# Will this change to a Trainium2 kernel pass its check?

The kernel runs 3 model parts in a row (whispe, codegen350, persimmon) on the 8 cores of one Trainium2 chip. It is written with Tile and Bass and kept as a source tree under src/, which a build step joins into one file. The check builds it, runs it in the instruction-level simulator with the race detector on, and compares the outputs with a reference. The source before the change passes.

## The change

~~~diff
--- a/src/common/consts.py
+++ b/src/common/consts.py
@@ -3,7 +3,7 @@
 MASKED = -1e30
 class Consts:
     def __init__(self, env, pool):
-        nc = env.nc
+        nc, self.pool = env.nc, pool
         self.ident = pool.tile([P, P], BF16, name="ident")
         make_identity(nc, self.ident[:])
         self.mask = pool.tile([P, P], BF16, name="causal")
--- a/src/common/fold.py
+++ b/src/common/fold.py
@@ -12,11 +12,14 @@
         else:
             env.nc.vector.tensor_scalar(w[:, kt, :], w[:, kt, :], gain[:, kt : kt + 1], None, op0=ALU.mult)
         yield
-def fold_twice(env, w, gain):
-    nc, half = env.nc, w.shape[1] // 2
+def scale_high(env, w, gain):
+    half = w.shape[1] // 2
+    for kt in range(half, 2 * half):
+        env.nc.gpsimd.tensor_scalar(w[:, kt, :], w[:, kt, :], gain[:, kt : kt + 1], 1.0, op0=ALU.mult, op1=ALU.mult)
+        yield
+def add_high(env, w, gain):
+    half = w.shape[1] // 2
     for kt in range(half):
-        low, high = w[:, kt, :], w[:, kt + half, :]
-        nc.scalar.mul(high, high, gain[:, kt + half : kt + half + 1])
-        nc.vector.scalar_tensor_tensor(low, low, gain[:, kt : kt + 1], high, op0=ALU.mult, op1=ALU.add)
+        env.nc.vector.scalar_tensor_tensor(w[:, kt, :], w[:, kt, :], gain[:, kt : kt + 1], w[:, kt + half, :], op0=ALU.mult, op1=ALU.add)
         yield
 
--- a/src/common/norms.py
+++ b/src/common/norms.py
@@ -1,5 +1,4 @@
 from src.common.env import ACT, ALU, BF16, F32, P
-from src.common.rsqrt import rsqrt
 CHUNK = 512
 def row_moments(env, pool, mv, x):
     nc = env.nc
@@ -29,10 +28,19 @@
     for t in range(tiles):
         nc.tensor.matmul(sums[:, 1, :], env.consts.ones[:], sq[:, t, :], start=t == 0, stop=t == tiles - 1)
     yield
-    h = rsqrt(env, pool, sums[:, 1, :], 1.0 / dim, eps)
+    std, scale = (pool.tile([P, n], F32, name=f"lc_{k}", bufs=1) for k in ("std", "scale"))
+    nc.scalar.activation(std[:], sums[:, 1, :], ACT.Sqrt, bias=eps_tile(env, pool, eps), scale=1.0 / dim)
+    nc.vector.reciprocal(scale[:], std[:])
     for first, out in outs.items():
         part = slice(first, first + out.shape[2])
-        scale = h[:, part].unsqueeze(1).broadcast_to(list(out.shape))
-        nc.vector.scalar_tensor_tensor(out, c[:, :, part], -2.0, scale, op0=ALU.mult, op1=ALU.mult)
+        nc.vector.tensor_tensor(out, c[:, :, part], scale[:, part].unsqueeze(1).broadcast_to(list(out.shape)), op=ALU.mult)
         sent(first)
+def eps_tile(env, pool, eps):
+    if not hasattr(env.consts, "eps"):
+        env.consts.eps = {}
+    if eps not in env.consts.eps:
+        tile = env.consts.pool.tile([P, 1], F32, name="eps")
+        env.nc.gpsimd.memset(tile[:], eps)
+        env.consts.eps[eps] = tile
+    return env.consts.eps[eps][:]
 
--- a/src/common/rsqrt.py
+++ b/src/common/rsqrt.py
@@ -1,23 +1,4 @@
-from src.common.env import ALU, F32, U32
-MAGIC = 0x5F3759DF
-STEPS = 3
-def rsqrt(env, pool, total, scale, eps):
-    nc = env.nc
-    shape = list(total.shape)
-    v, g, h, t = (pool.tile(shape, F32, name=f"rs_{n}", bufs=1) for n in "vght")
-    bits = pool.tile(shape, U32, name="rs_bits", bufs=1)
-    nc.vector.tensor_scalar(v[:], total, scale, eps, op0=ALU.mult, op1=ALU.add)
-    nc.vector.tensor_single_scalar(bits[:], v[:].bitcast(U32), 1, op=ALU.logical_shift_right)
-    nc.vector.tensor_scalar(bits[:], bits[:], -1.0, float(MAGIC), op0=ALU.mult, op1=ALU.add)
-    y = bits[:].bitcast(F32)
-    nc.vector.tensor_tensor(g[:], v[:], y, op=ALU.mult)
-    nc.vector.tensor_scalar(h[:], y, 0.5, None, op0=ALU.mult)
-    for step in range(STEPS):
-        nc.vector.tensor_tensor(t[:], g[:], h[:], op=ALU.mult)
-        if step < STEPS - 1:
-            nc.vector.scalar_tensor_tensor(g[:], t[:], 1.5, g[:], op0=ALU.subtract, op1=ALU.mult)
-        nc.vector.scalar_tensor_tensor(h[:], t[:], 1.5, h[:], op0=ALU.subtract, op1=ALU.mult)
-    return h
+from src.common.env import ALU
 def rsqrt_pool(env, out, var, eps, power):
     nc = env.nc
     nc.gpsimd.tensor_scalar(out, var, eps, 1.0, op0=ALU.add, op1=ALU.mult)
--- a/src/common/softmax.py
+++ b/src/common/softmax.py
@@ -1,8 +1,8 @@
 from src.common.env import ACT, ALU, AXIS, BF16, F32, P
 CHUNK = 512
 class Unit:
-    def __init__(self, q, k, v, head, head_dim, qt, keys, causal, out):
-        self.q, self.k, self.v, self.qt, self.keys, self.causal, self.out = q, k, v, qt, keys, causal, out
+    def __init__(self, q, k, v, head, head_dim, qt, keys, causal, out, urgent=False):
+        self.q, self.k, self.v, self.qt, self.keys, self.causal, self.out, self.urgent = q, k, v, qt, keys, causal, out, urgent
         self.e = slice(head * head_dim, (head + 1) * head_dim)
         self.tiles = keys // P
 class Pipeline:
@@ -40,19 +40,29 @@
         for rt in range(u.tiles):
             self.env.nc.tensor.matmul(u.out()[u.e, :], u.v[:, rt, u.e], u.pt[:, rt, :], start=rt == 0, stop=rt == u.tiles - 1)
     def run(self, units, after, warm=None):
-        n = len(units)
+        n, late = len(units), []
         for i in range(-2, n + 1):
             if i + 2 < n:
                 self.score(units[i + 2])
-            self.env.consts.warm(self.env, (warm or {}).get(i, 0), self.turns.next())
+            if i < 1:
+                self._warm(warm, i)
             if 0 <= i + 1 < n:
                 self.exp(units[i + 1])
             if 0 <= i < n:
                 self.divide(units[i])
+            for u in late:
+                after(u)
+            late = []
             if 0 <= i < n:
                 self.turn(units[i])
             if 0 <= i - 1:
                 self.mix(units[i - 1])
-                after(units[i - 1])
+                late = [units[i - 1]]
+            if late and (late[0].urgent or i == n):
+                after(late.pop())
+            if i > 0:
+                self._warm(warm, i)
             yield i
+    def _warm(self, warm, i):
+        self.env.consts.warm(self.env, (warm or {}).get(i, 0), self.turns.next())
 
--- a/src/persimmon/setup.py
+++ b/src/persimmon/setup.py
@@ -1,5 +1,5 @@
 from src.common.env import ALU, BF16, F32, P
-from src.common.fold import fold_bias, fold_twice
+from src.common.fold import add_high, fold_bias, scale_high
 from src.common.vectors import load_rows, turn_rows
 from src.persimmon import config as C
 class State:
@@ -23,8 +23,10 @@
     yield from fold_bias(env, ps, st.w_up, st.cols.exact("b_m"))
     st.b_up = const.tile([P, C.HT], F32, name="p_b_up")
     env.nc.vector.tensor_tensor(st.b_up[:], ps[:], st.cols.col("b_up"), op=ALU.add)
-    yield
-    yield from fold_twice(env, st.w_up, st.cols.col("g_m"))
+def scale(env, st):
+    return scale_high(env, st.w_up, st.cols.col("g_m"))
+def add(env, st):
+    return add_high(env, st.w_up, st.cols.col("g_m"))
 def place(env, st):
     a = env.arena
     st.hid = a.place("p.hid", [P, C.HT, C.TOKENS], BF16)
--- a/src/schedule.py
+++ b/src/schedule.py
@@ -29,7 +29,7 @@
         env.consts.warm(env, 26)
         att = whispe_front(env, const, pool, w)
         w_setup.place_hidden(env, w)
-        whispe_attention(env, const, pool, w, c, p, att)
+        whispe_attention(env, const, pool, w, c, att)
         whispe_mlp(env, const, pool, w, c, p)
         codegen(env, const, pool, w, c, p)
         persimmon(env, w, c, p)
@@ -70,41 +70,38 @@
     project.values(2)
     project.turned("q", 2)
     return att
-def whispe_attention(env, const, pool, w, c, p, att):
-    warm = env.consts.warm
+def whispe_attention(env, const, pool, w, c, att):
     fold = w_setup.fold(env, w, const)
-    p_fold = p_setup.fold(env, p, const)
     play((att, 2), fold)
     for _ in range(8):
         play(att, fold)
     c_setup.widen(env, c)
-    p_setup.turn(env, p, const)
     merge = w_merge.merge(env, w, pool, 0)
     play(merge, (att, 2))
-    for _ in range(8):
-        play(p_fold)
-        warm(env, 1, 5)
-    drain(merge)
-    play(p_fold, att, (p_fold, 3), att)
-    c_setup.turn(env, c, const)
-    drain(p_fold, att, fold)
+    drain(merge, att, fold)
+    env.consts.warm(env, 4, 5)
 def whispe_mlp(env, const, pool, w, c, p):
     fold = c_setup.fold(env, c, const)
-    play((fold, 14))
     merge = w_merge.merge(env, w, pool, 1)
     up = w_mlp.up(env, w, 1)
-    play(merge, up, (fold, 3), merge, up, merge, (fold, 3), up, merge, up)
-    weave(w_mlp.up(env, w, 0), fold)
-    drain(fold, w_mlp.down(env, w, 1, part(env, 0)), w_mlp.down(env, w, 0, part(env, 1)))
+    play(merge, up, merge, up, merge, up, merge, up)
+    c_setup.turn(env, c, const)
+    weave(w_mlp.up(env, w, 0), chain(fold))
+    play((fold, 4))
+    for b in (1, 0):
+        for _ in w_mlp.down(env, w, b, part(env, 1 - b)):
+            play((fold, 2))
+    p_setup.turn(env, p, const)
+    drain(fold)
     c_setup.place(env, c)
     finish = w_mlp.Finish(env, w, 0, 6)
-    up = w_mlp.up(env, w, 2)
+    up, p_fold = w_mlp.up(env, w, 2), p_setup.fold(env, p, const)
     play(up, up)
     finish.take(1, True)
-    play(up, up)
+    play(up, up, (p_fold, 4))
     finish.take(0, False)
     finish.write()
-    drain(c_norm.norm_in(env, c, pool, w.y0, 7), w_mlp.down(env, w, 2, part(env, 0)))
+    drain(c_norm.norm_in(env, c, pool, w.y0, 7), w_mlp.down(env, w, 2, part(env, 0)), p_fold, p_setup.scale(env, p))
 def codegen(env, const, pool, w, c, p):
     project = c_qkv.Project(env, c, pool)
     drain(project.run(1), c_mlp.up(env, c, 1))
@@ -115,9 +112,12 @@
     down = [c_mlp.Down(env, c, b, part(env, b)) for b in (0, 1)]
     weave(c_attention.attention(env, c, pool, 1), down[1].mlp())
     drain(down[1].attention())
-    drain(project.queries(0))
+    add = p_setup.add(env, p)
+    queries = project.queries(0)
+    play(queries, (add, 2))
+    drain(queries)
     att = c_attention.attention(env, c, pool, 0)
-    play((att, 3))
+    play((att, 2), add, att)
     c_mlp.finish(env, c, w.y0, 1, 7)
     p_setup.place(env, p)
     y1 = c.y1[:, :, 32:64]
@@ -128,7 +128,7 @@
     play(norm, att)
     drain(norm)
     p_finish.send_residual(env, p, y1)
-    drain(att, up, down[0].mlp())
+    drain(att, add, up, down[0].mlp())
     last = w_mlp.Finish(env, w, 1, 3)
     last.take(2, True)
     last.write()
--- a/src/whispe/attention.py
+++ b/src/whispe/attention.py
@@ -9,7 +9,7 @@
     units, banks, left = [], {}, [4, 2]
     for qt in order:
         for h in range(C.HEADS_HERE):
-            units.append(Unit(st.q, st.k, st.v, h, C.HEAD_DIM, qt, C.TOKENS, False, lambda qt=qt: mixed(qt)))
+            units.append(Unit(st.q, st.k, st.v, h, C.HEAD_DIM, qt, C.TOKENS, False, lambda qt=qt: mixed(qt), h and qt in (order[3], order[-1])))
     def mixed(qt):
         if qt not in banks:
             banks[qt] = a.bank(6, [P, P], F32, "w_m")
@@ -23,5 +23,5 @@
         left[g] -= 1
         if not left[g]:
             env.exchange.scatter(box.mix[g][:], st.mix[g][:].rearrange("p s i -> p (s i)"))
-    return pipe.run(units, after, {-1: 3, 0: 5, **{i: 2 for i in range(1, 12)}})
+    return pipe.run(units, after, {-1: 3, 0: 5, 1: 2, 2: 2, **{i: 1 for i in range(3, 12)}})
 
~~~

## Review

The diff splits fold_twice into scale_high and add_high and moves the persimmon turn and fold to later points of src/schedule.py. How does the schedule before the change order these steps, and which steps stand between them?

~~~text
$ cat -n src/schedule.py | sed -n '1,80p'
1	from src.codegen350 import attention as c_attention
2	from src.codegen350 import mlp as c_mlp
3	from src.codegen350 import norm_in as c_norm
4	from src.codegen350 import qkv as c_qkv
5	from src.codegen350 import setup as c_setup
6	from src.common.env import BF16, P, RANKS
7	from src.common.exchange import Exchange
8	from src.common.order import chain, drain, play, weave
9	from src.common.stream import Stream
10	from src.common.vectors import BiasRows
11	from src.persimmon import finish as p_finish
12	from src.persimmon import mlp as p_mlp
13	from src.persimmon import norm_in as p_norm
14	from src.persimmon import setup as p_setup
15	from src.whispe import attention as w_attention
16	from src.whispe import merge as w_merge
17	from src.whispe import mlp as w_mlp
18	from src.whispe import norm_in as w_norm
19	from src.whispe import qkv as w_qkv
20	from src.whispe import setup as w_setup
21	def run(env, stack, const, pool):
22	    env.stream, env.bias = Stream(env), BiasRows(env, const, 1024)
23	    w, c, p = w_setup.load(env, const), c_setup.load_small(env, const), p_setup.load_small(env, const)
24	    c_setup.load(env, c)
25	    p_setup.load(env, p, "w_up")
26	    env.exchange = Exchange(env, stack, 24)
27	    w_setup.place(env, w)
28	    with env.tc.manual_schedule():
29	        env.consts.warm(env, 26)
30	        att = whispe_front(env, const, pool, w)
31	        w_setup.place_hidden(env, w)
32	        whispe_attention(env, const, pool, w, c, p, att)
33	        whispe_mlp(env, const, pool, w, c, p)
34	        codegen(env, const, pool, w, c, p)
35	        persimmon(env, w, c, p)
36	def part(env, n):
37	    return env.arena.place(f"part{n % 2}", [P, RANKS, 256], BF16)
38	def whispe_front(env, const, pool, w):
39	    norm, project, warm = w_norm.NormIn(env, w, pool), w_qkv.Project(env, w), env.consts.warm
40	    w_setup.turn_gains(env, w, const)
41	    norm.moments(0)
42	    norm.normalize(0)
43	    norm.moments(1)
44	    norm.normalize(1)
45	    for tt in (2, 3, 4):
46	        norm.moments(tt)
47	    norm.turn(0, 2)
48	    warm(env, 2)
49	    norm.affine(0)
50	    w_setup.turn(env, w, const)
51	    norm.normalize(2)
52	    norm.normalize(3)
53	    norm.moments(5)
54	    project.turned("k", 0)
55	    project.turned("q", 0)
56	    project.values(0)
57	    norm.turn(1, 2)
58	    norm.affine(1)
59	    norm.normalize(4)
60	    norm.normalize(5)
61	    project.turned("k", 1)
62	    project.turned("q", 1)
63	    project.values(1)
64	    norm.turn(2, 2)
65	    warm(env, 3)
66	    norm.affine(2)
67	    project.turned("k", 2)
68	    att = w_attention.attention(env, w, pool, (2, 3, 0, 1, 4, 5))
69	    play(att)
70	    project.values(2)
71	    project.turned("q", 2)
72	    return att
73	def whispe_attention(env, const, pool, w, c, p, att):
74	    warm = env.consts.warm
75	    fold = w_setup.fold(env, w, const)
76	    p_fold = p_setup.fold(env, p, const)
77	    play((att, 2), fold)
78	    for _ in range(8):
79	        play(att, fold)
80	    c_setup.widen(env, c)
~~~

Line 69 plays the first attention step in whispe_front, and line 76 creates the persimmon fold in whispe_attention before the further attention steps; the run up to project.queries is still unread. The diff edits src/persimmon/setup.py. What do its turn, fold and place read and write, and does the bias fold need the raw w_up?

~~~text
$ cat -n src/persimmon/setup.py | sed -n '1,60p'
1	from src.common.env import ALU, BF16, F32, P
2	from src.common.fold import fold_bias, fold_twice
3	from src.common.vectors import load_rows, turn_rows
4	from src.persimmon import config as C
5	class State:
6	    pass
7	def load_small(env, const):
8	    st = State()
9	    w = lambda n: env.ins["persimmon_" + n]
10	    sec = env.stream.section("persimmon_small")
11	    st.rows, st.spans = load_rows(const, sec, {k: w(k) for k in ("g_m", "b_m", "b_up")}, "p", None)
12	    env.bias.add_load(sec, "p.b_down", w("b_down"), None)
13	    sec.issue()
14	    return st
15	def load(env, st, name, behind=None):
16	    sec = env.stream.section(f"persimmon_{name}")
17	    setattr(st, name, sec.weight(f"p.{name}", env.ins["persimmon_" + name], 8))
18	    sec.issue(behind=behind)
19	def turn(env, st, const):
20	    st.cols = turn_rows(env, const, env.arena.bank(3, [P, 128], BF16, "cols"), st.rows, st.spans, "p")
21	def fold(env, st, const):
22	    ps = env.arena.bank(3, [P, C.HT], F32, "fold")
23	    yield from fold_bias(env, ps, st.w_up, st.cols.exact("b_m"))
24	    st.b_up = const.tile([P, C.HT], F32, name="p_b_up")
25	    env.nc.vector.tensor_tensor(st.b_up[:], ps[:], st.cols.col("b_up"), op=ALU.add)
26	    yield
27	    yield from fold_twice(env, st.w_up, st.cols.col("g_m"))
28	def place(env, st):
29	    a = env.arena
30	    st.hid = a.place("p.hid", [P, C.HT, C.TOKENS], BF16)
31	    st.xn_own = a.place("p.xn_own", [P, C.KH, C.BLOCK], BF16)
32	    st.twice = a.place("p.twice", [P, 2, C.KH, C.BLOCK], BF16)
33	    st.x_flat = a.place("p.x_flat", [P, 2, C.TOKENS], BF16)
34	    st.y2 = a.place("p.y2", [P, C.TT, C.COLS], BF16)
~~~

Lines 19 to 27 show that cols and the bias fold both take bank 3, that the bias fold takes st.w_up, and that in the old code fold_twice follows it. Bank sharing is one hazard, and the order of bias fold and scaling another. Grounds: env.arena.bank in those lines. What does the arena do when a bank is taken again while an earlier holder is in use?

~~~text
$ cat -n src/common/arena.py | sed -n '1,75p'
1	from concourse import mybir
2	BANK, FLOAT32 = 2048, mybir.dt.float32
3	BLOCKS = range(3)
4	def _row(base, *items):
5	    out = {}
6	    for name, size in items:
7	        out[name] = (base, size)
8	        base += size
9	    return out
10	def _end(row):
11	    return max(a + n for a, n in row.values())
12	_W1 = _row(0, ("w.w_k", 2048), ("w.w_q", 2048), ("w.w_v", 2048), ("w.w_o", 16384), ("w.w_up", 8192), ("w.w_down", 8192))
13	_W2 = _row(_end(_W1), ("c.w_kqv", 6144), ("c.w_o", 2048), ("c.w_up", 8192), ("c.w_down", 8192))
14	_W3 = _row(_end(_W2), ("p.w_up", 32768), ("p.w_down", 32768))
15	_HID = _row(0, *[(f"w.hid{b}", 2048) for b in BLOCKS])
16	_P_ACT = _row(_W1["w.w_o"][0], ("p.hid", 4096), ("p.xn_own", 512), ("p.twice", 1024))
17	_IN = _row(_end(_W3), ("in.mix0", 1024), ("in.mix1", 512), *[(f"in.h{b}", 4096) for b in BLOCKS], *[(f"in.parts{b}", 4096) for b in BLOCKS], ("in.cols", 1024))
18	_FRONT = _row(_end(_IN), *[(f"w.x{t}", 2048) for t in range(6)], ("w.q", 1536), ("w.k", 1536), ("w.v", 1536), ("w.h", 12288))
19	_SOFT = _row(_end(_IN), *[(f"w.p{i}", 1536) for i in BLOCKS], *[(f"w.pt{i}", 1536) for i in BLOCKS])
20	_C_ACT = _row(_end(_IN), ("c.h_own", 1024), ("c.q", 1024), ("c.k", 1024), ("c.v", 1024), ("c.mix", 1024), ("c.hid", 4096),
21	              *[(f"c.p{i}", 1024) for i in range(2)], *[(f"c.pt{i}", 1024) for i in range(2)], ("c.y1", 1024))
22	_TABLES = _row(_FRONT["w.h"][0], ("c.wide", 2048))
23	_PART = _row(_FRONT["w.h"][0], ("part0", 4096), ("part1", 4096), ("w.rows", 2048), ("c.rows", 2048))
24	_BACK = _row(_end(_FRONT), ("w.mix0", 1024), ("w.mix1", 512), ("w.x1", 3072), *[(f"w.h2_own{b}", 512) for b in BLOCKS], ("w.y0", 1536), ("w.own", 2048))
25	_P_BACK = _row(_end(_FRONT), ("p.x_flat", 1024), ("p.y2", 1024), ("p.pos0", 1024), ("p.pos1", 1024))
26	PLAN = {**_W1, **_W2, **_W3, **_HID, **_P_ACT, **_IN, **_FRONT, **_SOFT, **_C_ACT, **_TABLES, **_PART, **_BACK, **_P_BACK}
27	class Arena:
28	    def __init__(self, env, stack):
29	        self.sbuf = stack.enter_context(env.tc.tile_pool(name="arena", bufs=1))
30	        self.psum = stack.enter_context(env.tc.psum_pool(name="banks", bufs=1))
31	    def place(self, name, shape, dtype):
32	        at, size = PLAN[name]
33	        n = {"bfloat16": 2, "float32": 4}[dtype.name]
34	        for d in shape[1:]:
35	            n *= d
36	        assert n <= size, (name, n, size)
37	        return self.sbuf.tile(list(shape), dtype, name=name.replace(".", "_"), offset=at)
38	    def bank(self, first, shape, dtype, name):
39	        return self.psum.tile(list(shape), dtype, name=name, tag=f"bank{first}_{name}", offset=first * BANK)
40	class Banks:
41	    def __init__(self, arena, firsts, name):
42	        self.arena, self.firsts, self.name, self.n = arena, firsts, name, 0
43	    def next(self):
44	        return self.firsts[self.n % len(self.firsts)]
45	    def take(self, shape, dtype):
46	        first = self.next()
47	        self.n += 1
48	        return self.arena.bank(first, shape, dtype, self.name)
49	class Ring:
50	    def __init__(self, arena, names):
51	        self.arena, self.names, self.n = arena, names, 0
52	    def take(self, shape, dtype):
53	        self.n += 1
54	        return self.arena.place(self.names[(self.n - 1) % len(self.names)], shape, dtype)
~~~

The arena itself adds no guard: it places tiles at fixed offsets, and lines 22 and 23 start c.wide and part0 at the same offset, that of w.h. The changed order plays the codegen fold between w_mlp.down steps. Does src/codegen350/setup.py read c.wide in that fold, and which banks does it hold?

~~~text
$ cat -n src/codegen350/setup.py | sed -n '1,75p'
1	from src.common.consts import make_pair_swap
2	from src.common.env import ALU, BF16, F32, P
3	from src.common.fold import fold_bias, fold_gain
4	from src.common.vectors import load_rows, turn_rows
5	from src.codegen350 import config as C
6	class State:
7	    pass
8	def load_small(env, const):
9	    st = State()
10	    w = lambda n: env.ins["codegen350_" + n]
11	    sec = env.stream.section("codegen_small")
12	    st.rows, st.spans = load_rows(const, sec, {k: w(k) for k in ("g_a", "b_a", "b_up")}, "c", None)
13	    env.bias.add_load(sec, "c.b_down", w("b_down"), None)
14	    st.tables = {}
15	    for n in ("cos", "sin"):
16	        st.tables[n] = const.tile([P, C.TT, C.ROTATED // 2], BF16, name=f"{n}_rows")
17	        sec.add(st.tables[n], st.tables[n][:], w(n).rearrange("(t p) j -> p t j", p=P), None)
18	    sec.issue()
19	    return st
20	def load(env, st):
21	    w = lambda n: env.ins["codegen350_" + n]
22	    sec = env.stream.section("codegen")
23	    st.w_kqv = env.arena.place("c.w_kqv", [P, C.KT, 3 * P], BF16)
24	    src = lambda n: w(n).rearrange("(t p) n -> p t n", p=P)
25	    sec.group(st.w_kqv, [(st.w_kqv[:, :, n * P : (n + 1) * P], src(f"w_{x}")) for n, x in enumerate("kqv")])
26	    for n, pieces in (("w_up", 4), ("w_o", 1), ("w_down", 4)):
27	        setattr(st, n, sec.weight(f"c.{n}", w(n), pieces))
28	    sec.issue()
29	def widen(env, st):
30	    nc = env.nc
31	    st.wide = env.arena.place("c.wide", [P, 2, C.TT, P], BF16)
32	    for n, rest in enumerate((1.0, 0.0)):
33	        wide, rows = st.wide[:, n, :, :], st.tables[("cos", "sin")[n]]
34	        nc.gpsimd.memset(wide, rest)
35	        for h in range(C.HEADS_HERE):
36	            pair = wide[:, :, h * C.HEAD_DIM : h * C.HEAD_DIM + C.ROTATED].rearrange("p t (j two) -> p t j two", two=2)
37	            for two in range(2):
38	                nc.gpsimd.tensor_copy(pair[:, :, :, two], rows[:])
39	def turn(env, st, const):
40	    nc = env.nc
41	    st.cols = turn_rows(env, const, env.arena.bank(3, [P, 128], BF16, "cols"), st.rows, st.spans, "c")
42	    st.cos, st.sin = (const.tile([P, C.TOKENS], BF16, name=f"c_{n}") for n in ("cos", "sin"))
43	    for n, table in enumerate((st.cos, st.sin)):
44	        turned = env.arena.bank(3, [P, C.TT, P], BF16, "table")
45	        for t in range(C.TT):
46	            nc.tensor.transpose(turned[:, t, :], st.wide[:, n, t, :], env.consts.ident[:])
47	        nc.scalar.copy(table[:], turned[:].rearrange("p t q -> p (t q)"))
48	    st.swap = make_pair_swap(env, const, env.consts.ident, C.HEADS_HERE, C.HEAD_DIM, C.ROTATED)
49	def fold(env, st, const):
50	    ps = env.arena.bank(3, [P, 3 + C.HT], F32, "fold")
51	    yield from fold_bias(env, ps[:, :3], st.w_kqv, st.cols.exact("b_a"))
52	    yield from fold_bias(env, ps[:, 3:], st.w_up, st.cols.exact("b_a"))
53	    st.bias = const.tile([P, 3 + C.HT], F32, name="c_bias")
54	    env.nc.vector.tensor_copy(st.bias[:, :3], ps[:, :3])
55	    env.nc.vector.tensor_scalar(st.bias[:, 1:2], ps[:, 1:2], C.SCALE, None, op0=ALU.mult)
56	    env.nc.vector.tensor_tensor(st.bias[:, 3:], ps[:, 3:], st.cols.col("b_up"), op=ALU.add)
57	    yield
58	    yield from fold_gain(env, st.w_kqv, st.cols.col("g_a"))
59	    yield from fold_gain(env, st.w_up, st.cols.col("g_a"))
60	def place(env, st):
61	    a = env.arena
62	    st.h_own = a.place("c.h_own", [P, C.BLOCKS, C.KT, C.BLOCK], BF16)
63	    st.q, st.k, st.mix = (a.place(f"c.{n}", [P, C.TOKENS], BF16) for n in ("q", "k", "mix"))
64	    st.v = a.place("c.v", [P, C.TT, P], BF16)
65	    st.hid = a.place("c.hid", [P, C.HT, C.TOKENS], BF16)
66	    st.y1 = a.place("c.y1", [P, C.KT, C.OWN], BF16)
~~~

The first schedule read stopped inside whispe_attention, with its remaining steps unseen. Which steps come after c_setup.widen up to persimmon, and what do queries, attention and persimmon have ahead of them?

~~~text
$ cat -n src/schedule.py | sed -n '80,155p'
80	    c_setup.widen(env, c)
81	    p_setup.turn(env, p, const)
82	    merge = w_merge.merge(env, w, pool, 0)
83	    play(merge, (att, 2))
84	    for _ in range(8):
85	        play(p_fold)
86	        warm(env, 1, 5)
87	    drain(merge)
88	    play(p_fold, att, (p_fold, 3), att)
89	    c_setup.turn(env, c, const)
90	    drain(p_fold, att, fold)
91	def whispe_mlp(env, const, pool, w, c, p):
92	    fold = c_setup.fold(env, c, const)
93	    play((fold, 14))
94	    merge = w_merge.merge(env, w, pool, 1)
95	    up = w_mlp.up(env, w, 1)
96	    play(merge, up, (fold, 3), merge, up, merge, (fold, 3), up, merge, up)
97	    weave(w_mlp.up(env, w, 0), fold)
98	    drain(fold, w_mlp.down(env, w, 1, part(env, 0)), w_mlp.down(env, w, 0, part(env, 1)))
99	    c_setup.place(env, c)
100	    finish = w_mlp.Finish(env, w, 0, 6)
101	    up = w_mlp.up(env, w, 2)
102	    play(up, up)
103	    finish.take(1, True)
104	    play(up, up)
105	    finish.take(0, False)
106	    finish.write()
107	    drain(c_norm.norm_in(env, c, pool, w.y0, 7), w_mlp.down(env, w, 2, part(env, 0)))
108	def codegen(env, const, pool, w, c, p):
109	    project = c_qkv.Project(env, c, pool)
110	    drain(project.run(1), c_mlp.up(env, c, 1))
111	    keys = project.run(0, False)
112	    play(keys)
113	    p_setup.load(env, p, "w_down", project.last)
114	    drain(keys)
115	    down = [c_mlp.Down(env, c, b, part(env, b)) for b in (0, 1)]
116	    weave(c_attention.attention(env, c, pool, 1), down[1].mlp())
117	    drain(down[1].attention())
118	    drain(project.queries(0))
119	    att = c_attention.attention(env, c, pool, 0)
120	    play((att, 3))
121	    c_mlp.finish(env, c, w.y0, 1, 7)
122	    p_setup.place(env, p)
123	    y1 = c.y1[:, :, 32:64]
124	    norm = p_norm.norm_in(env, p, pool, y1, 6)
125	    play(norm)
126	    play(att)
127	    up = c_mlp.up(env, c, 0)
128	    play(norm, att)
129	    drain(norm)
130	    p_finish.send_residual(env, p, y1)
131	    drain(att, up, down[0].mlp())
132	    last = w_mlp.Finish(env, w, 1, 3)
133	    last.take(2, True)
134	    last.write()
135	    drain(down[0].attention())
136	def persimmon(env, w, c, p):
137	    drain(p_mlp.up(env, p))
138	    w_mlp.rows_out(env, w, 7)
139	    p_finish.take_residual(env, p)
140	    down = p_mlp.down(env, p, 0)
141	    play((down, 2))
142	    c_mlp.finish(env, c, w.y0, 0, 6)
143	    play(down)
144	    c_mlp.rows_out(env, c, 7)
145	    drain(down, p_mlp.down(env, p, 1))
146	    finish = [p_finish.Finish(env, p, tt, 2 + tt) for tt in range(2)]
147	    env.consts.warm(env, 6, 7)
148	    finish[0].take()
149	    env.consts.warm(env, 8, 7)
150	    finish[1].take()
~~~

Answered: the codegen fold holds bank 3 and does not name c.wide; turn reads c.wide at line 46, and the changed order calls it before part is placed. Now open: bank 3 under w_mlp.up, w_mlp.down and Finish, which the changed order mixes with both folds. Which banks, tiles and engines does src/whispe/mlp.py take?

~~~text
$ cat -n src/whispe/mlp.py | sed -n '1,75p'
1	from src.common.arena import Banks
2	from src.common.env import ACT, ALU, BF16, F32, P, RANKS
3	from src.common.mlp import Partial, hidden, total
4	from src.whispe import config as C
5	def up(env, st, b, banks=(0, 1)):
6	    def gelu(t, ps):
7	        env.nc.scalar.activation(st.hid[b][:, t, :], ps, ACT.Gelu_apprx_tanh, bias=st.b_up[:, t : t + 1])
8	    return hidden(env, Banks(env.arena, banks, "w_up"), st.w_up, lambda kt: env.exchange.inbox.h[b][:, :, kt, :], C.HT, gelu)
9	def down(env, st, b, part, banks=(2, 3, 4, 5)):
10	    terms = [(st.w_down[:, ht, :], st.hid[b][:, ht, :]) for ht in range(C.HT)]
11	    yield from Partial(env, Banks(env.arena, banks, "w_dn"), part, C.KT, ("dve", "act")).add(terms, True, True)
12	    env.exchange.scatter(env.exchange.inbox.parts[b][:], part[:].rearrange("p s f -> p (s f)"))
13	class Finish:
14	    def __init__(self, env, st, g, bank):
15	        self.env, self.st = env, st
16	        self.first, self.last = C.GROUPS[g]
17	        self.ps = env.arena.bank(bank, [P, C.KT, self.last - self.first], F32, "w_sum")
18	    def take(self, b, start):
19	        at = b * C.BLOCK - self.first
20	        parts = self.env.exchange.inbox.parts[b][:].rearrange("p r (k i) -> p r k i", i=C.BLOCK)
21	        total(self.env, self.ps[:, :, at : at + C.BLOCK], parts, self.env.consts.ident, start=start)
22	    def write(self):
23	        own = slice(self.first, self.last)
24	        for ct in range(C.KT):
25	            self.env.bias.onto_features("w.b_down", self.ps[:, ct, :], ct, True)
26	        self.env.nc.vector.tensor_tensor(self.st.y0[:, :, own], self.ps[:], self.st.x1[:, :, own], op=ALU.add)
27	def rows_out(env, st, bank):
28	    nc, y0 = env.nc, env.exchange.inbox.y0
29	    ps = env.arena.bank(bank, [C.OWN, C.DIM], BF16, "w_rows")
30	    for kt in range(C.KT):
31	        nc.tensor.transpose(ps[:, kt * P : (kt + 1) * P], st.y0[:, kt, :], env.consts.ident[:])
32	    rows = env.arena.place("w.rows", [C.OWN, C.DIM], BF16)
33	    nc.scalar.copy(rows[:], ps[:])
34	    by_core = y0[:, :].rearrange("(b r i) n -> r b i n", r=RANKS, i=C.BLOCK)
35	    env.exchange.to_zero(y0[:, :], lambda r: by_core[r], rows[:], lambda: nc.sync.dma_start(env.outs[0][:, :], y0[:, :]))
~~~

The setup lines showed the folds delegating to fold_bias, fold_gain and fold_twice, and the schedule driving them with play, weave and drain. Which lines make up the folds and order helpers, where is each bank taken over src/, and where are the turned rows and exact columns made?

~~~text
$ grep -rnE '\.bank\(|Banks\(|def (play|weave|drain|chain|fold_|exact|col|turn_rows|warm)|rsqrt\(' src
src/common/arena.py:48:        return self.arena.bank(first, shape, dtype, self.name)
src/common/order.py:1:def play(*line):
src/common/order.py:9:def drain(*stages):
src/common/order.py:13:def chain(*stages):
src/common/order.py:23:def weave(main, *others, every=1, first=0):
src/common/consts.py:17:    def warm(self, env, n, bank=7):
src/common/consts.py:18:        ps = env.arena.bank(bank, [P, 512], F32, "warm") if n else None
src/common/vectors.py:5:    def col(self, name, t=None):
src/common/vectors.py:8:    def exact(self, name):
src/common/vectors.py:21:def turn_rows(env, pool, bank, rows, spans, name):
src/common/fold.py:2:def fold_bias(env, ps, w, bias):
src/common/fold.py:8:def fold_gain(env, w, gain, engine="dve"):
src/common/fold.py:15:def fold_twice(env, w, gain):
src/common/rsqrt.py:4:def rsqrt(env, pool, total, scale, eps):
src/common/norms.py:32:    h = rsqrt(env, pool, sums[:, 1, :], 1.0 / dim, eps)
src/whispe/norm_in.py:9:        self.banks = Banks(env.arena, range(4), "turn")
src/whispe/mlp.py:8:    return hidden(env, Banks(env.arena, banks, "w_up"), st.w_up, lambda kt: env.exchange.inbox.h[b][:, :, kt, :], C.HT, gelu)
src/whispe/mlp.py:11:    yield from Partial(env, Banks(env.arena, banks, "w_dn"), part, C.KT, ("dve", "act")).add(terms, True, True)
src/whispe/mlp.py:17:        self.ps = env.arena.bank(bank, [P, C.KT, self.last - self.first], F32, "w_sum")
src/whispe/mlp.py:29:    ps = env.arena.bank(bank, [C.OWN, C.DIM], BF16, "w_rows")
src/whispe/setup.py:45:    ps = env.arena.bank(7, [P, C.HT], F32, "fold")
src/whispe/setup.py:56:    st.cols = turn_rows(env, const, env.arena.bank(7, [P, 128], BF16, "cols"), st.rows, st.spans, "w")
src/whispe/merge.py:8:    y = env.arena.bank(7, [P, C.KT, last - first], F32, "w_y")
src/whispe/merge.py:20:    sums = env.arena.bank(5, [P, 2, last - first], F32, "w_ln")
src/whispe/attention.py:8:    pipe = Pipeline(env, pool, Banks(a, (0, 2), "w_s"), Banks(a, (4,), "w_t"), *rings)
src/whispe/attention.py:15:            banks[qt] = a.bank(6, [P, P], F32, "w_m")
src/whispe/qkv.py:7:        self.banks = Banks(env.arena, (4, 5, 6, 7), "qkv")
src/persimmon/norm_in.py:5:    sums = env.arena.bank(bank, [P, 2, C.BLOCK], F32, "p_ln")
src/persimmon/mlp.py:11:    return hidden(env, Banks(env.arena, (4, 5, 6), "p_up"), st.w_up[:, : C.KH, :], lambda kt: env.exchange.inbox.h[2][:, :, kt, :], C.HT, square_relu)
src/persimmon/mlp.py:14:    banks = Banks(env.arena, (4, 5, 0, 1), "p_dn")
src/persimmon/setup.py:20:    st.cols = turn_rows(env, const, env.arena.bank(3, [P, 128], BF16, "cols"), st.rows, st.spans, "p")
src/persimmon/setup.py:22:    ps = env.arena.bank(3, [P, C.HT], F32, "fold")
src/persimmon/finish.py:13:        self.ps = env.arena.bank(bank, [P, C.COLS], F32, "p_sum")
src/codegen350/norm_in.py:6:    sums = env.arena.bank(bank, [P, 2, C.OWN], F32, "c_ln")
src/codegen350/mlp.py:10:    return hidden(env, Banks(env.arena, (0, 1), "c_up"), st.w_up, lambda kt: env.exchange.inbox.h[b][:, :, kt, :], C.HT, gelu)
src/codegen350/mlp.py:14:        self.sum = Partial(env, Banks(env.arena, (4, 5, 6, 7), "c_dn"), part, C.KT, ("dve", "act"))
src/codegen350/mlp.py:24:    ps = env.arena.bank(bank, [P, C.KT, C.BLOCK], F32, "c_sum")
src/codegen350/mlp.py:31:    ps = env.arena.bank(bank, [C.OWN, C.DIM], BF16, "c_rows")
src/codegen350/setup.py:41:    st.cols = turn_rows(env, const, env.arena.bank(3, [P, 128], BF16, "cols"), st.rows, st.spans, "c")
src/codegen350/setup.py:44:        turned = env.arena.bank(3, [P, C.TT, P], BF16, "table")
(46 lines in all)
~~~

Answered: both folds hold bank 3, and line 9 of src/whispe/mlp.py gives w_mlp.down banks 2, 3, 4 and 5. The changed order plays four persimmon fold steps before w_mlp.down(2) and drains the rest after it. How many steps does fold_bias in src/common/fold.py (a grep hit) take, and does a step leave the bank between matmuls?

~~~text
$ cat -n src/common/fold.py | sed -n '1,22p'
1	from src.common.env import ALU, P
2	def fold_bias(env, ps, w, bias):
3	    k_tiles = w.shape[1]
4	    for t in range(w.shape[2] // P):
5	        for kt in range(k_tiles):
6	            env.nc.tensor.matmul(ps[:, t : t + 1], w[:, kt, t * P : (t + 1) * P], bias[:, kt : kt + 1], start=kt == 0, stop=kt == k_tiles - 1)
7	        yield
8	def fold_gain(env, w, gain, engine="dve"):
9	    for kt in range(w.shape[1]):
10	        if engine == "pool":
11	            env.nc.gpsimd.tensor_scalar(w[:, kt, :], w[:, kt, :], gain[:, kt : kt + 1], 1.0, op0=ALU.mult, op1=ALU.mult)
12	        else:
13	            env.nc.vector.tensor_scalar(w[:, kt, :], w[:, kt, :], gain[:, kt : kt + 1], None, op0=ALU.mult)
14	        yield
15	def fold_twice(env, w, gain):
16	    nc, half = env.nc, w.shape[1] // 2
17	    for kt in range(half):
18	        low, high = w[:, kt, :], w[:, kt + half, :]
19	        nc.scalar.mul(high, high, gain[:, kt + half : kt + half + 1])
20	        nc.vector.scalar_tensor_tensor(low, low, gain[:, kt : kt + 1], high, op0=ALU.mult, op1=ALU.add)
21	        yield
~~~

The grep put play, drain, chain and weave in src/common/order.py, and the schedule counts fold steps through them. What do they advance per turn, does drain finish one stage before the next, and what does chain yield?

~~~text
$ cat -n src/common/order.py | sed -n '1,40p'
1	def play(*line):
2	    for item in line:
3	        stage, n = item if isinstance(item, tuple) else (item, 1)
4	        for _ in range(n):
5	            if hasattr(stage, "__next__"):
6	                next(stage, None)
7	            else:
8	                stage()
9	def drain(*stages):
10	    for stage in stages:
11	        for _ in stage:
12	            pass
13	def chain(*stages):
14	    for stage in stages:
15	        if hasattr(stage, "__next__"):
16	            yield from stage
17	        else:
18	            made = stage()
19	            if hasattr(made, "__next__"):
20	                yield from made
21	            else:
22	                yield
23	def weave(main, *others, every=1, first=0):
24	    rest = chain(*others)
25	    for n, _ in enumerate(main):
26	        if n >= first and (n - first) % every == every - 1:
27	            next(rest, None)
28	    drain(rest)
~~~

The bank clash turns on how many tiles each fold covers and how many steps w_mlp.down takes. Which sizes does each config give, and how do hidden and Partial in src/common/mlp.py, imported at line 3 of src/whispe/mlp.py, yield and take banks?

~~~text
$ grep -rnE '^(HT|KT|KH|TT|DIM|HIDDEN|BLOCKS|BLOCK|TOKENS|OWN|P|RANKS|COLS|HT, |KT, |[A-Z_, ]+) ?= |yield|banks\.(take|next)' src
src/common/arena.py:3:BLOCKS = range(3)
src/common/arena.py:15:_HID = _row(0, *[(f"w.hid{b}", 2048) for b in BLOCKS])
src/common/arena.py:16:_P_ACT = _row(_W1["w.w_o"][0], ("p.hid", 4096), ("p.xn_own", 512), ("p.twice", 1024))
src/common/arena.py:17:_IN = _row(_end(_W3), ("in.mix0", 1024), ("in.mix1", 512), *[(f"in.h{b}", 4096) for b in BLOCKS], *[(f"in.parts{b}", 4096) for b in BLOCKS], ("in.cols", 1024))
src/common/arena.py:18:_FRONT = _row(_end(_IN), *[(f"w.x{t}", 2048) for t in range(6)], ("w.q", 1536), ("w.k", 1536), ("w.v", 1536), ("w.h", 12288))
src/common/arena.py:19:_SOFT = _row(_end(_IN), *[(f"w.p{i}", 1536) for i in BLOCKS], *[(f"w.pt{i}", 1536) for i in BLOCKS])
src/common/arena.py:20:_C_ACT = _row(_end(_IN), ("c.h_own", 1024), ("c.q", 1024), ("c.k", 1024), ("c.v", 1024), ("c.mix", 1024), ("c.hid", 4096),
src/common/arena.py:22:_TABLES = _row(_FRONT["w.h"][0], ("c.wide", 2048))
src/common/arena.py:23:_PART = _row(_FRONT["w.h"][0], ("part0", 4096), ("part1", 4096), ("w.rows", 2048), ("c.rows", 2048))
src/common/arena.py:24:_BACK = _row(_end(_FRONT), ("w.mix0", 1024), ("w.mix1", 512), ("w.x1", 3072), *[(f"w.h2_own{b}", 512) for b in BLOCKS], ("w.y0", 1536), ("w.own", 2048))
src/common/arena.py:25:_P_BACK = _row(_end(_FRONT), ("p.x_flat", 1024), ("p.y2", 1024), ("p.pos0", 1024), ("p.pos1", 1024))
src/common/arena.py:26:PLAN = {**_W1, **_W2, **_W3, **_HID, **_P_ACT, **_IN, **_FRONT, **_SOFT, **_C_ACT, **_TABLES, **_PART, **_BACK, **_P_BACK}
src/common/stream.py:3:RING = 26
src/common/mlp.py:2:SPAN, BLOCK = 256, 32
src/common/mlp.py:7:        ps = banks.take([P, SPAN], F32)
src/common/mlp.py:11:        yield
src/common/mlp.py:19:            ps = self.open.get(pair) or self.banks.take([P, 2, SPAN], F32)
src/common/mlp.py:28:            yield
src/common/order.py:16:            yield from stage
src/common/order.py:20:                yield from made
src/common/order.py:22:                yield
src/common/consts.py:3:MASKED = -1e30
src/common/env.py:3:ALU, ACT = mybir.AluOpType, mybir.ActivationFunctionType
src/common/env.py:4:AXIS = mybir.AxisListType
src/common/env.py:5:RANKS, P = 8, 128
src/common/fold.py:7:        yield
src/common/fold.py:14:        yield
src/common/fold.py:21:        yield
src/common/exchange.py:4:GROUPS = [list(range(RANKS))]
src/common/softmax.py:2:CHUNK = 512
src/common/softmax.py:57:            yield i
src/common/rsqrt.py:2:MAGIC = 0x5F3759DF
src/common/rsqrt.py:3:STEPS = 3
src/common/norms.py:3:CHUNK = 512
src/common/norms.py:24:    yield
src/common/norms.py:31:    yield
src/whispe/config.py:1:ALL = ("core_a", "core_b", "hbm")
src/whispe/config.py:2:TOKENS, DIM, HEADS, HEAD_DIM, HIDDEN = 768, 1024, 16, 64, 4096
src/whispe/config.py:3:EPS, SCALE = 1e-5, 0.125
src/whispe/config.py:4:HEADS_HERE = 2
(102 lines in all)
~~~

Answered: fold_bias yields once per 128 output columns, drain runs stages in turn, and weave ends by draining the codegen fold before down. Lines 19 and 28 of src/common/mlp.py place Partial. Open is whether down(2) takes bank 3 and whether four steps end the persimmon bias fold. What do HT, KT, DIM and the pair lines give?

~~~text
$ grep -rnE '^ *([A-Z_]+, )*(HT|KT|KH|TT|HIDDEN|DIM|TOKENS|GROUPS)(, [A-Z_]+)* *= |pair in|pair =|self\.open|pairs|for p_?t? in|\.weight\(|def weight' src
src/common/stream.py:22:    def group(self, tile, pairs, queue=None):
src/common/stream.py:23:        self.jobs.append((tile, pairs, queue or self.stream.env.nc.sync))
src/common/stream.py:24:    def weight(self, name, dram, pieces=1, queue=None):
src/common/stream.py:39:            for tile, pairs, queue in self.jobs:
src/common/stream.py:41:                for out, src in pairs:
src/common/stream.py:43:                done[(sem, 16 * len(pairs))] = [tile]
src/common/stream.py:46:        for tile, pairs, queue in self.jobs:
src/common/stream.py:48:            for out, src in pairs:
src/common/mlp.py:15:        self.banks, self.open = banks, {}
src/common/mlp.py:18:        for pair in range(self.tiles // 2):
src/common/mlp.py:19:            ps = self.open.get(pair) or self.banks.take([P, 2, SPAN], F32)
src/common/mlp.py:20:            self.open[pair] = ps
src/common/exchange.py:4:GROUPS = [list(range(RANKS))]
src/common/exchange.py:47:    return sum(bin(get_dma_mask_from_physical(p, phys[0])).count("1") for p in phys)
src/whispe/config.py:2:TOKENS, DIM, HEADS, HEAD_DIM, HIDDEN = 768, 1024, 16, 64, 4096
src/whispe/config.py:8:GROUPS = ((0, 64), (64, 96))
src/whispe/config.py:9:KT = DIM // 128
src/whispe/config.py:10:HT = HIDDEN // 8 // 128
src/whispe/config.py:11:TT = TOKENS // 128
src/whispe/setup.py:30:        setattr(st, n, sec.weight(f"w.{n}", w(n), pieces))
src/persimmon/config.py:2:TOKENS, DIM, HIDDEN, EPS = 256, 2048, 8192, 1e-5
src/persimmon/config.py:5:KH = HALF // 128
src/persimmon/config.py:6:KT = DIM // 128
src/persimmon/config.py:7:HT = HIDDEN // 8 // 128
src/persimmon/config.py:9:TT = TOKENS // 128
src/persimmon/setup.py:17:    setattr(st, name, sec.weight(f"p.{name}", env.ins["persimmon_" + name], 8))
src/codegen350/config.py:2:TOKENS, DIM, HEADS, HEAD_DIM, HIDDEN, ROTATED = 512, 1024, 16, 64, 4096, 32
src/codegen350/config.py:8:KT = DIM // 128
src/codegen350/config.py:9:HT = HIDDEN // 8 // 128
src/codegen350/config.py:10:TT = TOKENS // 128
src/codegen350/setup.py:27:        setattr(st, n, sec.weight(f"c.{n}", w(n), pieces))
src/codegen350/setup.py:36:            pair = wide[:, :, h * C.HEAD_DIM : h * C.HEAD_DIM + C.ROTATED].rearrange("p t (j two) -> p t j two", two=2)
~~~

The arena lines showed tiles placed at fixed offsets with the guard left to Tile. If down(2) takes bank 3 while the persimmon fold tile still has later matmuls, the rule for overlapping tiles decides the outcome. What do the docs say of a tile allocated over one that is still in use under a manual schedule?

~~~text
$ grep -rnE '[Oo]verlap|[Dd]eadlock|[Rr]elease|last (use|access)|offset=' docs
(library or docs, not printed)
~~~

Answered: src/persimmon/config.py gives HIDDEN 8192, so HT is 8192/8/128 = 8, while whispe KT is 1024/128 = 8. The docs grep pointed to line 48 of 02-tile.md: tiles with offsets may overlap, and a first write waits on earlier-written tiles. The full rule was cut off in the print, so whether that wait covers later uses is not shown. Does the check stop on bank 3?

## Verdict

1. The change starts the persimmon fold in whispe_mlp, plays four steps, then drains w_mlp.down(2) before draining the fold. Before, the fold ended in whispe_attention, ahead of any down.
2. The fold tile lies in bank 3 (src/persimmon/setup.py:22). fold_bias yields per output tile (src/common/fold.py:4-7). With HT = 8192/8/128 = 8, four of its eight groups are still unissued, and so is the read of ps at line 25.
3. w_mlp.down takes banks 2, 3, 4, 5 (src/whispe/mlp.py:9). Partial takes one per pair (src/common/mlp.py:18-19); with KT = 8 there are likely four pairs, the second in bank 3.
4. The arena has no guard (src/common/arena.py:38-39), so Tile makes the first write in bank 3 wait for the earlier tile. That tile's remaining matmuls stand behind this write on the same engine under the manual schedule, so a cycle is likely. The printed rule was cut off; a bad read remains the open alternative.
5. The codegen fold is closed: weave drains its rest (src/common/order.py:28) before down. c.wide is read by turn (src/codegen350/setup.py:46), issued before part0 is placed.
6. Scaling follows the persimmon bias fold in drain, so the raw weights are read first. add_high is issued after it; its overlap with p.w_down is absent in the plan (arena line 14).
7. Not opened and open: the softmax order, the constants pool for eps, the Sqrt path and the turned-row tiles. Bank 3 weighs most.

Forecast: deadlock.

## The check

~~~text
tile_stack_whispe_codegen350_persimmon.py: 32 modules, 1171 lines
E   concourse.bass_interp.DeadlockException: Deadlock detected!
E   Tile w_dn_1694 (needed by I-1695, InstMatmult from src/common/mlp.py:25) is waiting for a slot of tag 'bank3_w_dn' of pool 'banks' (bufs=1); live tiles on the bytes of that tag's free slots: fold_1570.
E   If tiles on the same bytes must be live at the same time, give one of them other bytes, for example with offset= or a larger ring window.
Core 0 deadlocked waiting for tile slot w_dn_1694 (space=PSUM, bytes=262144, tag=Some("bank3_w_dn_banks_105")) in I-1695
(cores stuck: [0]; every core's waits and its program are in check.log)
1 failed
~~~

## Finding the cause

The check stopped on w_dn_1694 in bank 3, with fold_1570 live there, as the trace weighed most. src/common/mlp.py line 25 issued the waiting matmul. When does hidden finish with its bank and how many banks may Partial keep open, that is, could down(2) run on banks other than 3?

~~~text
$ cat -n src/common/mlp.py | sed -n '1,50p'
1	from src.common.env import F32, P
2	SPAN, BLOCK = 256, 32
3	def hidden(env, banks, w, src, tiles, evacuate):
4	    nc = env.nc
5	    k_tiles = w.shape[1]
6	    for t in range(tiles):
7	        ps = banks.take([P, SPAN], F32)
8	        for kt in range(k_tiles):
9	            nc.tensor.matmul(ps[:], w[:, kt, t * P : (t + 1) * P], src(kt), start=kt == 0, stop=kt == k_tiles - 1)
10	        evacuate(t, ps[:])
11	        yield
12	class Partial:
13	    def __init__(self, env, banks, part, tiles, engines):
14	        self.env, self.part, self.tiles, self.engines = env, part, tiles, engines
15	        self.banks, self.open = banks, {}
16	    def add(self, terms, first, last):
17	        nc = self.env.nc
18	        for pair in range(self.tiles // 2):
19	            ps = self.open.get(pair) or self.banks.take([P, 2, SPAN], F32)
20	            self.open[pair] = ps
21	            for j in range(2):
22	                out = slice((2 * pair + j) * P, (2 * pair + j + 1) * P)
23	                for n, (w, src) in enumerate(terms):
24	                    start = first and n == 0 and j == 0
25	                    nc.tensor.matmul(ps[:, j, :], w[:, out], src, start=start, stop=last and n == len(terms) - 1, skip_group_check=True)
26	            if last:
27	                self._evacuate(pair, ps)
28	            yield
29	    def _evacuate(self, pair, ps):
30	        nc = self.env.nc
31	        dst = self.part[:, :, 2 * pair * BLOCK : (2 * pair + 2) * BLOCK].rearrange("p s (j i) -> p j s i", j=2)
32	        src = ps[:].rearrange("p j (s i) -> p j s i", i=BLOCK)
33	        if self.engines[pair % len(self.engines)] == "act":
34	            nc.scalar.copy(dst, src)
35	        else:
36	            nc.vector.tensor_copy(dst, src)
37	def total(env, ps, parts, ident, more=(), start=True):
38	    terms = [parts[:, r, :] for r in range(8)] + list(more)
39	    for n, term in enumerate(terms):
40	        env.nc.tensor.matmul(ps, ident[:], term, start=start and n == 0, stop=False, skip_group_check=True)
~~~

The message also leaves the epsilon tile open: the diff allots one tile named eps per distinct value in the constants pool. Which epsilon values do the configs of src/ set, and which calls pass them?

~~~text
$ grep -rnE 'EPS|eps' src
src/common/rsqrt.py:2:def rsqrt_pool(env, out, var, eps, power):
src/common/rsqrt.py:4:    nc.gpsimd.tensor_scalar(out, var, eps, 1.0, op0=ALU.add, op1=ALU.mult)
src/common/norms.py:16:def norm_columns(env, pool, sums, outs, x, x_bf16, eps, sent):
src/common/norms.py:32:    nc.scalar.activation(std[:], sums[:, 1, :], ACT.Sqrt, bias=eps_tile(env, pool, eps), scale=1.0 / dim)
src/common/norms.py:38:def eps_tile(env, pool, eps):
src/common/norms.py:39:    if not hasattr(env.consts, "eps"):
src/common/norms.py:40:        env.consts.eps = {}
src/common/norms.py:41:    if eps not in env.consts.eps:
src/common/norms.py:42:        tile = env.consts.pool.tile([P, 1], F32, name="eps")
src/common/norms.py:43:        env.nc.gpsimd.memset(tile[:], eps)
src/common/norms.py:44:        env.consts.eps[eps] = tile
src/common/norms.py:45:    return env.consts.eps[eps][:]
src/whispe/config.py:3:EPS, SCALE = 1e-5, 0.125
src/whispe/norm_in.py:16:        rsqrt_pool(env, self.rstd[:, one], self.mv[:, tt, 1:2], C.EPS, env.consts.minus_half[:, :1])
src/whispe/merge.py:26:    yield from norm_columns(env, pool, sums, outs, st.x1[:, :, own], near[:], C.EPS, sent)
src/persimmon/config.py:2:TOKENS, DIM, HIDDEN, EPS = 256, 2048, 8192, 1e-5
src/persimmon/norm_in.py:7:    yield from norm_columns(env, pool, sums, {0: st.xn_own[:]}, y1, y1, C.EPS, send)
src/codegen350/config.py:3:EPS, SCALE = 1e-5, 0.125
src/codegen350/norm_in.py:11:    yield from norm_columns(env, pool, sums, outs, x, x, C.EPS, sent)
~~~

The message names bank 3 at the down of the changed schedule. Which lines of the changed src/schedule.py stand between the first persimmon fold step and the drain that ends it?

~~~text
$ cat -n src/schedule.py | sed -n '73,135p'
73	def whispe_attention(env, const, pool, w, c, att):
74	    fold = w_setup.fold(env, w, const)
75	    play((att, 2), fold)
76	    for _ in range(8):
77	        play(att, fold)
78	    c_setup.widen(env, c)
79	    merge = w_merge.merge(env, w, pool, 0)
80	    play(merge, (att, 2))
81	    drain(merge, att, fold)
82	    env.consts.warm(env, 4, 5)
83	def whispe_mlp(env, const, pool, w, c, p):
84	    fold = c_setup.fold(env, c, const)
85	    merge = w_merge.merge(env, w, pool, 1)
86	    up = w_mlp.up(env, w, 1)
87	    play(merge, up, merge, up, merge, up, merge, up)
88	    c_setup.turn(env, c, const)
89	    weave(w_mlp.up(env, w, 0), chain(fold))
90	    play((fold, 4))
91	    for b in (1, 0):
92	        for _ in w_mlp.down(env, w, b, part(env, 1 - b)):
93	            play((fold, 2))
94	    p_setup.turn(env, p, const)
95	    drain(fold)
96	    c_setup.place(env, c)
97	    finish = w_mlp.Finish(env, w, 0, 6)
98	    up, p_fold = w_mlp.up(env, w, 2), p_setup.fold(env, p, const)
99	    play(up, up)
100	    finish.take(1, True)
101	    play(up, up, (p_fold, 4))
102	    finish.take(0, False)
103	    finish.write()
104	    drain(c_norm.norm_in(env, c, pool, w.y0, 7), w_mlp.down(env, w, 2, part(env, 0)), p_fold, p_setup.scale(env, p))
105	def codegen(env, const, pool, w, c, p):
106	    project = c_qkv.Project(env, c, pool)
107	    drain(project.run(1), c_mlp.up(env, c, 1))
108	    keys = project.run(0, False)
109	    play(keys)
110	    p_setup.load(env, p, "w_down", project.last)
111	    drain(keys)
112	    down = [c_mlp.Down(env, c, b, part(env, b)) for b in (0, 1)]
113	    weave(c_attention.attention(env, c, pool, 1), down[1].mlp())
114	    drain(down[1].attention())
115	    add = p_setup.add(env, p)
116	    queries = project.queries(0)
117	    play(queries, (add, 2))
118	    drain(queries)
119	    att = c_attention.attention(env, c, pool, 0)
120	    play((att, 2), add, att)
121	    c_mlp.finish(env, c, w.y0, 1, 7)
122	    p_setup.place(env, p)
123	    y1 = c.y1[:, :, 32:64]
124	    norm = p_norm.norm_in(env, p, pool, y1, 6)
125	    play(norm)
126	    play(att)
127	    up = c_mlp.up(env, c, 0)
128	    play(norm, att)
129	    drain(norm)
130	    p_finish.send_residual(env, p, y1)
131	    drain(att, add, up, down[0].mlp())
132	    last = w_mlp.Finish(env, w, 1, 3)
133	    last.take(2, True)
134	    last.write()
135	    drain(down[0].attention())
~~~

Answered: hidden finishes with its bank at each evacuate, and Partial evacuates each pair before its yield when last is true, so down(2) can use bank 0 once up(2) is issued. The three EPS values are all 1e-5, so one eps tile serves. Line 101 exhausts up(2) before line 104. Does moving the second pair from bank 3 to bank 0 clear the build and the run?

The message names w_dn_1694 waiting for a slot of bank 3, with fold_1570 live there, at src/common/mlp.py:25. Line 101 of src/schedule.py issues four of the eight groups of the persimmon fold; line 104 then drains w_mlp.down(2), and only afterwards p_fold. Down takes banks 2, 3, 4 and 5 for its four pairs (KT = 1024/128 = 8), so its second pair needs bank 3. The fold tile is released after its last use, the tensor_tensor of src/persimmon/setup.py:25, which needs the fold's remaining matmuls; under the manual schedule those stand behind the waiting matmul on the same engine, so neither can proceed. The change set this off by moving the fold out of whispe_attention and across down(2). Bank 0 is free there: the four tiles of up(2) alternate between banks 0 and 1, and each is evacuated before that point.

~~~diff
--- a/src/schedule.py
+++ b/src/schedule.py
@@ -101,7 +101,7 @@
     play(up, up, (p_fold, 4))
     finish.take(0, False)
     finish.write()
-    drain(c_norm.norm_in(env, c, pool, w.y0, 7), w_mlp.down(env, w, 2, part(env, 0)), p_fold, p_setup.scale(env, p))
+    drain(c_norm.norm_in(env, c, pool, w.y0, 7), w_mlp.down(env, w, 2, part(env, 0), (2, 0, 4, 5)), p_fold, p_setup.scale(env, p))
 def codegen(env, const, pool, w, c, p):
     project = c_qkv.Project(env, c, pool)
     drain(project.run(1), c_mlp.up(env, c, 1))
~~~

The wait on bank 3 disappears, because down(2) uses banks 2, 0, 4 and 5 while the fold keeps bank 3 until its read. The build likely completes and the kernel likely passes; the softmax order and the turned-row tiles were not read and remain the likeliest places for another failure.

~~~text
tile_stack_whispe_codegen350_persimmon.py: 32 modules, 1171 lines
Relative error of output 0 in the simulator: 3.471e-03
Relative error of output 1 in the simulator: 5.095e-03
Relative error of output 2 in the simulator: 5.961e-03
1 passed
~~~

## Why

In the changed src/schedule.py, line 101 plays four steps of p_fold, and line 104 drains w_mlp.down(2) before the rest of p_fold. The fold tile in bank 3 then still has four of its eight matmul groups and its read at src/persimmon/setup.py:25 to come. Down's default banks are 2, 3, 4 and 5, so its second pair asks for bank 3. The build stopped with w_dn_1694 waiting for a slot of bank3_w_dn while fold_1570 was live there; the fold's remaining steps stood behind that matmul in program order. Moving that one pair to bank 0, with the order unchanged, gave a pass.

In these runs, taking bank 3 for down(2) between the persimmon fold's first group and its final read failed, while finishing that fold before any whispe down, or keeping down(2) off bank 3, held.

Read before the verdict: src/schedule.py:1-80, src/persimmon/setup.py:1-60, src/common/arena.py:1-75, src/codegen350/setup.py:1-75, src/schedule.py:80-155, src/whispe/mlp.py:1-75, src/common/fold.py:1-22, src/common/order.py:1-40.
